# Will this change to a Trainium2 kernel pass its check?

The kernel runs 3 model parts in a row (falcon3, mt5d, qwen306) on the 8 cores of one Trainium2 chip. It is written with Tile and Bass and kept as a source tree under src/, which a build step joins into one file. The check builds it, runs it in the instruction-level simulator with the race detector on, and compares the outputs with a reference. The source before the change passes.

## The change

~~~diff
--- a/src/common/consts.py
+++ b/src/common/consts.py
@@ -49,34 +49,35 @@
     def col(self, name):
         lo, hi = self.at[name]
         return self.cols[:, lo:hi]
+    def load_vector(self, k, batch, name, n, how):
+        lo, hi = self.at[name]
+        src = k.ins[name]
+        if how == "half":
+            for h in (0, 64):
+                batch.load(self.raw, self.raw[h:h + 64, lo:hi], src.rearrange("o p -> p o"))
+        elif how == "pairs":
+            batch.load(self.raw, self.raw[:, lo:hi].rearrange("p (c m) -> p c m", m=2), src.rearrange("(c p m) -> p c m", p=128, m=2))
+        else:
+            batch.load(self.raw, self.raw[:, lo:hi], src.rearrange(how, p=128))
     def load_first(self, k):
-        load, ins = k.small.load, k.ins
-        ident = load(self.ident_f, self.ident_f[:], self.tables["ident_f"][:, :])
-        cols = []
-        for name, n, how in COLS:
-            lo, hi = self.at[name]
-            if how == "half":
-                for h in (0, 64):
-                    cols.append(load(self.raw, self.raw[h:h + 64, lo:hi], ins[name].rearrange("o p -> p o")))
-            elif how == "pairs":
-                cols.append(load(self.raw, self.raw[:, lo:hi].rearrange("p (c m) -> p c m", m=2), ins[name].rearrange("(c p m) -> p c m", p=128, m=2)))
-            else:
-                cols.append(load(self.raw, self.raw[:, lo:hi], ins[name].rearrange(how, p=128)))
-            if name == "falcon3_g_m":
-                first = list(cols)
-        k.V.wait(ident)
+        b = k.batch[0]
+        b.load(self.ident_f, self.ident_f[:], self.tables["ident_f"][:, :])
+        for name, n, how in COLS[:2]:
+            self.load_vector(k, b, name, n, how)
+        k.V.wait(b.close())
         self.ident_in = k.V.up(k.dve.tensor_copy(self.ident[:], self.ident_f[:]))
-        k.V.wait(*first)
         self.gain_in = k.V.up(k.dve.tensor_copy(self.cols[:, 0:18], self.raw[:, 0:18]))
-        self.rest = cols
     def load_rest(self, k):
-        load = k.small.load
+        b = k.batch[2]
         for n in ("causal", "turn", "pair"):
-            load(getattr(self, n), getattr(self, n)[:], self.tables[n][:, :])
-        load(self.key_at, self.key_at[:], self.tables["key_at"][:, :].to_broadcast([128, 192]))
-        load(self.core, self.core[:], self.tables["core"][ds(k.rank, 1), :, :].rearrange("c p n -> (c p) n"))
+            b.load(getattr(self, n), getattr(self, n)[:], self.tables[n][:, :])
+        b.load(self.key_at, self.key_at[:], self.tables["key_at"][:, :].to_broadcast([128, 192]))
+        b.load(self.core, self.core[:], self.tables["core"][ds(k.rank, 1), :, :].rearrange("c p n -> (c p) n"))
+        for name, n, how in COLS[2:]:
+            self.load_vector(k, b, name, n, how)
+        self.rest_in = b.close()
     def finish(self, k):
-        k.V.wait(*self.rest)
+        k.V.wait(self.rest_in)
         k.V.up(k.dve.tensor_copy(self.cols[:, 18:56], self.raw[:, 18:56]))
     def fill(self, k):
         k.pool.memset(self.ones_f[:], 1.0)
--- a/src/common/kernel.py
+++ b/src/common/kernel.py
@@ -2,7 +2,7 @@
 from concourse import mybir
 from src.common.arena import BF16, Arena
 from src.common.lines import Line
-from src.common.stream import Stream
+from src.common.stream import Batch, Stream
 ACT = mybir.ActivationFunctionType
 ALU = mybir.AluOpType
 X = mybir.AxisListType.X
@@ -17,8 +17,8 @@
         self.pe, self.act, self.dve, self.pool, self.sp = nc.tensor, nc.scalar, nc.vector, nc.gpsimd, nc.sync
         self.arena = Arena(nc)
         self.bank = self.arena.bank
-        self.w = Stream(self, self.S, "w")
-        self.small = Stream(self, self.A, "c", 4)
+        self.w = Stream(self)
+        self.batch = [Batch(self, f"c{i}") for i in range(3)]
         self.y0_all = nc.dram_tensor("y0_all", [256, 2048], BF16)
         self.y1_all = nc.dram_tensor("y1_all", [192, 768], BF16)
         self.tail_all = nc.dram_tensor("tail_all", [256, 384], BF16)
--- a/src/common/stream.py
+++ b/src/common/stream.py
@@ -1,12 +1,12 @@
 from src.common.lines import Counter
-DEPTH = 6
+DEPTH = 4
 class Stream:
-    def __init__(self, k, line, name, depth=DEPTH):
-        self.k, self.line = k, line
-        self.slots = [Counter(k, f"{name}{i}") for i in range(depth)]
+    def __init__(self, k):
+        self.k, self.line = k, k.S
+        self.slots = [Counter(k, f"w{i}") for i in range(DEPTH)]
         self.i = 0
     def load(self, tensor, dst, src):
-        slot = self.slots[self.i % len(self.slots)]
+        slot = self.slots[self.i % DEPTH]
         self.i += 1
         self.line.wait((slot, slot.n))
         mark = slot.up(self.line.eng.dma_start(out=dst, in_=src), 16)
@@ -14,4 +14,14 @@
         return mark
     def hold(self, *marks):
         self.line.wait(*marks)
+class Batch:
+    def __init__(self, k, name):
+        self.k, self.count, self.tensors = k, Counter(k, name), {}
+    def load(self, tensor, dst, src):
+        self.count.up(self.k.act.dma_start(out=dst, in_=src), 16)
+        self.tensors[id(tensor)] = tensor
+    def close(self):
+        mark = (self.count, self.count.n)
+        self.k.section.finish(mark, *self.tensors.values())
+        return mark
 
--- a/src/falcon3/attention.py
+++ b/src/falcon3/attention.py
@@ -48,5 +48,5 @@
     k.section.finish(mixed(k, 1, p.rows[1]), p.mix[1])
     k.section.uses(p.p[1], p.pT[1], p.v, k.bank[3], k.bank[5], k.c.ident)
 def send(k, t):
-    k.x.gather(k.f.mix_all[:, t], k.f.mix[t][:], "R p f -> S p R f")
+    k.x.gather(k.f.mix_all[t][:], k.f.mix[t][:], "R p f -> S p R f")
 
--- a/src/falcon3/ffn.py
+++ b/src/falcon3/ffn.py
@@ -5,25 +5,16 @@
     p, c = k.f, k.c
     b = k.bank[7 - t]
     col = p.small[:, 12 + t:13 + t]
-    mm = k.P.up(k.pe.matmul(b[:, 256 + t:257 + t], p.ssq_all[:, t, :], c.ones_f[0:8, 0:1], start=True, stop=True))
-    ready = norms.rsqrt(k, col, b[:, 256 + t:257 + t], DIM, mm)
+    mm = k.P.up(k.pe.matmul(b[:, 256:257], p.ssq_all[:, 128 * t:128 * t + 128], c.ones_f[0:8, 0:1], start=True, stop=True))
+    ready = norms.rsqrt(k, col, b[:, 256:257], DIM, mm)
     return norms.across(k, p.rbc[:, 128 * t:128 * t + 128], col, p.diag2, b, t, ready)
-def columns(p, tokens, j):
-    c, m = j // 2, j % 2
-    if tokens < 2:
-        return p.x1_all[:, tokens, c, 128 * m:128 * m + 128]
-    return p.x1_all[:, :, c, 128 * m:128 * m + 128]
-def gate_up(k, m, tokens, lo, hi, bank):
+def gate_up(k, m, t, group):
     p = k.f
-    b = k.bank[bank]
-    at, n = (128 * tokens, 128) if tokens < 2 else (0, 256)
     for i, w in enumerate((p.gate[m // 4], p.up[m // 4])):
-        for j in (*range(lo, hi, 2), *range(lo + 1, hi, 2)):
-            out = b[:, 256 * i + at:256 * i + at + n]
-            if tokens == 2:
-                out = out.rearrange("p (t n) -> p t n", t=2)
-            mm = k.pe.matmul(out, w[:, j, 128 * (m % 4):128 * (m % 4) + 128], columns(p, tokens, j),
-                             start=i == 0 and j == 0 and tokens != 1, stop=j == 15, skip_group_check=True)
+        out = k.bank[m][:, 256 * i + 128 * t:256 * i + 128 * t + 128]
+        for j in (*range(8 * group, 8 * group + 8, 2), *range(8 * group + 1, 8 * group + 8, 2)):
+            mm = k.pe.matmul(out, w[:, j, 128 * (m % 4):128 * (m % 4) + 128], p.x1_all[t][:, j // 2, 128 * (j % 2):128 * (j % 2) + 128],
+                             start=i == 0 and j == 0 and t == 0, stop=j == 15, skip_group_check=True)
     return mm
 def unit(k, m, bank, full, rows):
     p = k.f
@@ -40,26 +31,30 @@
     k.V.wait(th_in)
     k.V.wait(k.V.up(k.dve.scalar_tensor_tensor(th[:], th[:], 1.0, g[:, 0, :], ALU.add, ALU.mult)))
     return k.V.up(k.dve.scalar_tensor_tensor(p.hid[:, m, :], th[:], 0.5, g[:, 1, :], ALU.mult, ALU.mult))
+def tiles(k, h, rows):
+    p = k.f
+    for t in range(2):
+        for m in range(4 * h, 4 * h + 4):
+            mm = gate_up(k, m, t, 0)
+            if h == 0 and t == 1 and m == 0:
+                p.started = k.P.up(mm)
+        if h == 0:
+            rows.append(factors(k, t))
+    for m in range(4 * h, 4 * h + 4):
+        gate_up(k, m, 0, 1)
+        full = k.P.up(gate_up(k, m, 1, 1))
+        scaled, th = unit(k, m, m, full, rows)
+        p.bank_free[m] = scaled
+        p.ths.append(th)
+        if m:
+            p.hid_in.append(close(k, m - 1, p.ths[m - 1]))
+    return full
 def run(k):
     p = k.f
-    for m in range(4):
-        gate_up(k, m, 0, 0, 8, m)
-    rows = [factors(k, 0)]
-    for m in range(4):
-        gate_up(k, m, 1, 0, 8, m)
-    rows.append(factors(k, 1))
-    p.hid_in, ths, p.bank_free = [], [], {}
-    for m in range(8):
-        if m < 4:
-            full = p.half_done = k.P.up(gate_up(k, m, 2, 8, 16, m))
-        else:
-            k.P.wait(*rows)
-            full = k.P.up(gate_up(k, m, 2, 0, 16, m))
-        scaled, th = unit(k, m, m, full, rows)
-        p.bank_free[m] = scaled
-        ths.append(th)
-        if m:
-            p.hid_in.append(close(k, m - 1, ths[m - 1]))
-    p.hid_in.append(close(k, 7, ths[7]))
-    k.section.uses(*p.gate, *p.up, p.x1_all, p.ssq_all, p.small, p.rbc, p.diag2, *p.glu, *p.th, p.hid, *k.bank, k.c.ones_f, k.c.ident_f, k.c.eps)
+    p.hid_in, p.ths, p.bank_free, rows = [], [], {}, []
+    p.half_done = tiles(k, 0, rows)
+    k.P.wait(*rows)
+    tiles(k, 1, rows)
+    p.hid_in.append(close(k, 7, p.ths[7]))
+    k.section.uses(*p.gate, *p.up, *p.x1_all, p.ssq_all, p.small, p.rbc, p.diag2, *p.glu, *p.th, p.hid, *k.bank, k.c.ones_f, k.c.ident_f, k.c.eps)
 
--- a/src/falcon3/front.py
+++ b/src/falcon3/front.py
@@ -38,7 +38,7 @@
     for t, bank in enumerate((7, 2)):
         rows = norms.across(k, p.rbc[:, 128 * t:128 * t + 128], p.small[:, t:t + 1], p.diag, k.bank[bank], t, p.factors_in)
     b = k.bank[3].bitcast(BF16)
-    k.P.wait(*p.turn_in, p.xT_in[7])
+    k.P.wait(p.first_in, p.xT_in[7])
     for i, src in enumerate((p.cos_rows, p.sin_rows)):
         for t in range(2):
             full = k.pe.transpose(b[:, 256 * i + 128 * t:256 * i + 128 * t + 128], src[:, t, :], c.ident[:])
--- a/src/falcon3/load.py
+++ b/src/falcon3/load.py
@@ -1,5 +1,4 @@
 from src.common.kernel import ds
-CONST = ("falcon3_cos", "falcon3_sin")
 def x(k):
     src = k.ins["falcon3_x"].rearrange("(t p) d -> p t d", p=128)
     p = k.f
@@ -15,27 +14,25 @@
         for h in range(2):
             for n in names:
                 p.w_in[n].append(paired(k, getattr(p, "w" + n), "falcon3_w_" + n, 4 * h, 4 * h + 4))
-def turn_rows(k):
-    p = k.f
-    p.turn_in = [k.small.load(dst, dst[:], k.ins[name].rearrange("(t p) d -> p t d", p=128))
-                 for dst, name in ((p.cos_rows, "falcon3_cos"), (p.sin_rows, "falcon3_sin"))]
-def own_columns(k):
-    p = k.f
+def first(k):
+    p, b = k.f, k.batch[1]
+    for dst, name in ((p.cos_rows, "falcon3_cos"), (p.sin_rows, "falcon3_sin")):
+        b.load(dst, dst[:], k.ins[name].rearrange("(t p) d -> p t d", p=128))
     own = k.ins["falcon3_x"][:, ds(k.rank * 256, 256)]
-    p.own_in = k.small.load(p.x_own, p.x_own[:], own.rearrange("(t p) d -> p t d", p=128))
+    b.load(p.x_own, p.x_own[:], own.rearrange("(t p) d -> p t d", p=128))
+    p.first_in = b.close()
 def wo(k):
-    paired(k, k.f.wo, "falcon3_w_o", 0, 8)
-def gate_up(k, h, groups=1):
-    p = k.f
-    n = 8 // groups
-    for g in range(groups):
-        for tensor, name in ((p.gate[h], "falcon3_w_gate"), (p.up[h], "falcon3_w_up")):
-            src = k.ins[name].rearrange("(c p m) n -> p c m n", p=128, m=2)
-            dst = tensor[:].rearrange("p (c m) n -> p c m n", m=2)
-            for m in range(2):
-                k.w.load(tensor, dst[:, n * g:n * g + n, m, :], src[:, n * g:n * g + n, m, 512 * h:512 * h + 512])
+    for h in range(2):
+        paired(k, k.f.wo, "falcon3_w_o", 4 * h, 4 * h + 4)
+def gate_up(k, h, group):
+    p, c = k.f, slice(4 * group, 4 * group + 4)
+    for tensor, name in ((p.gate[h], "falcon3_w_gate"), (p.up[h], "falcon3_w_up")):
+        src = k.ins[name].rearrange("(c p m) n -> p c m n", p=128, m=2)
+        dst = tensor[:].rearrange("p (c m) n -> p c m n", m=2)
+        for m in range(2):
+            k.w.load(tensor, dst[:, c, m, :], src[:, c, m, 512 * h:512 * h + 512])
 def down(k):
     src = k.ins["falcon3_w_down"].rearrange("(k p) n -> p k n", p=128)
-    for lo, hi in ((0, 768), (768, 1408), (1408, 2048)):
-        k.w.load(k.f.down, k.f.down[:, :, lo:hi], src[:, :, lo:hi])
+    for j in range(8):
+        k.w.load(k.f.down, k.f.down[:, j, :], src[:, j, :])
 
--- a/src/falcon3/plan.py
+++ b/src/falcon3/plan.py
@@ -15,10 +15,10 @@
             self.up.append(B.take(f"f_up{h}", [128, 16, 512], BF16, (F_FRONT, last)))
         self.down = a.region("C").take("f_down", [128, 8, 2048], BF16, (F_FRONT, M_QKV))
         E = a.region("E")
-        self.mix_all = E.take("f_mix_all", [128, 2, 8, 256], BF16, (F_ATT, F_WO2))
-        self.x1_all = E.take("f_x1_all", [128, 2, 8, 256], BF16, (F_WO, F_FFN2))
+        self.mix_all = [E.take(f"f_mix_all{t}", [128, 8, 256], BF16, (F_ATT, F_WO2)) for t in range(2)]
+        self.x1_all = [E.take(f"f_x1_all{t}", [128, 8, 256], BF16, (F_WO, F_FFN2)) for t in range(2)]
         self.x1_own = E.take("f_x1_own", [128, 8, 64], BF16, (F_WO2, M_SELF))
-        self.ssq_all = E.take("f_ssq_all", [8, 2, 128], F32, (F_WO, F_FFN))
+        self.ssq_all = E.take("f_ssq_all", [8, 256], F32, (F_WO, F_FFN))
         self.part_in = a.region("E", 0).take("f_part_in", [128, 8, 512], BF16, (F_DOWN, M_SELF))
         self.part = a.region("E", 8).take("f_part", [128, 8, 512], BF16, (F_DOWN, M_QKV))
         self.junk = a.region("E", 8).take("f_junk", [128, 2048], BF16, EARLY)
@@ -39,7 +39,7 @@
         self.x1g = [W.take(f"f_x1g{t}", [128, 256], BF16, (F_WO, F_FFN)) for t in range(2)]
         self.sq = [W.take(f"f_sq{t}", [128, 256], BF16, (F_WO, F_WO2)) for t in range(2)]
         self.x1b = W.take("f_x1b", [128, 8, 64], BF16, (F_WO, F_FFN))
-        self.ssq = [W.take(f"f_ssq{t}", [1, 128], F32, (F_WO, F_FFN)) for t in range(2)]
+        self.ssq = W.take("f_ssq", [1, 256], F32, (F_WO, F_FFN))
         self.diag2 = W.take("f_diag2", [128, 2, 128], F32, (F_WO, F_FFN))
         T = a.region("S", 16, 5)
         self.s = [T.take(f"f_s{t}", [128, 256], F32, (F_ATT, F_ATT)) for t in range(2)]
--- a/src/falcon3/wo.py
+++ b/src/falcon3/wo.py
@@ -5,7 +5,7 @@
 def own_x(k):
     p = k.f
     b = k.bank[6].bitcast(BF16)
-    k.P.wait(p.v_in, p.own_in)
+    k.P.wait(p.v_in, p.first_in)
     for m in range(2):
         for t in range(2):
             full = k.pe.transpose(b[:, 256 * m + 128 * t:256 * m + 128 * t + 128], p.x_own[:, t, pairs(m)], k.c.ident[:])
@@ -17,26 +17,29 @@
     b = k.bank[t]
     for m in range(2):
         for j in range(16):
-            mm = k.pe.matmul(b[:, 128 * m:128 * m + 128], p.wo[:, j, pairs(m)], p.mix_all[:, t, j // 2, 128 * (j % 2):128 * (j % 2) + 128],
+            mm = k.pe.matmul(b[:, 128 * m:128 * m + 128], p.wo[:, j, pairs(m)], p.mix_all[t][:, j // 2, 128 * (j % 2):128 * (j % 2) + 128],
                              start=j == 0 and m == 0, stop=j == 15, skip_group_check=True)
     half = slice(128 * t, 128 * t + 128)
     k.V.wait(k.P.up(mm))
-    x1 = k.V.up(k.dve.tensor_tensor(p.x1f[t][:], b[:, 0:256].rearrange("p (m n) -> p m n", m=2), p.x_ownT[:, :, half], ALU.add))
-    p.x1_in = x1
-    k.A.wait(x1)
-    sq = k.A.up(k.act.activation(p.sq[t][:], p.x1f[t][:].rearrange("p m n -> p (m n)"), ACT.Square))
+    p.x1_in = k.V.up(k.dve.tensor_tensor(p.x1f[t][:], b[:, 0:256].rearrange("p (m n) -> p m n", m=2), p.x_ownT[:, :, half], ALU.add))
     gain = c.col("falcon3_g_m").unsqueeze(2).to_broadcast([128, 2, 128])
-    k.V.wait(x1)
+    k.V.wait(p.x1_in)
     gained = k.V.up(k.dve.tensor_tensor(p.x1g[t][:].rearrange("p (m n) -> p m n", m=2), p.x1f[t][:], gain, ALU.mult))
-    k.P.wait(sq)
-    for m in range(2):
-        mm = k.pe.matmul(k.bank[2 + t][0:1, 0:128], c.ones[:, 0:1], p.sq[t][:, 128 * m:128 * m + 128], start=m == 0, stop=m == 1)
+    k.A.wait(p.x1_in)
+    p.sq_in = k.A.up(k.act.activation(p.sq[t][:], p.x1f[t][:].rearrange("p m n -> p (m n)"), ACT.Square))
+    k.section.finish(gained, p.x1g[t])
+    k.section.uses(p.wo, p.mix_all[t], p.x1f[t], p.sq[t], p.x_ownT, b, c.cols)
+def squares(k):
+    p = k.f
+    b = k.bank[2]
+    k.P.wait(p.sq_in)
+    for t in range(2):
+        for m in range(2):
+            mm = k.pe.matmul(b[0:1, 128 * t:128 * t + 128], k.c.ones[:, 0:1], p.sq[t][:, 128 * m:128 * m + 128],
+                             start=t == 0 and m == 0, stop=m == 1, skip_group_check=True)
     k.A.wait(k.P.up(mm))
-    ssq = k.A.up(k.act.copy(p.ssq[t][:], k.bank[2 + t][0:1, 0:128]))
-    s = k.section
-    s.finish(gained, p.x1g[t])
-    s.finish(ssq, p.ssq[t])
-    s.uses(p.wo, p.mix_all, p.x1f[t], p.sq[t], p.x_ownT, k.bank[t], k.bank[2 + t], c.cols, c.ones)
+    k.section.finish(k.A.up(k.act.copy(p.ssq[:], b[0:1, 0:256])), p.ssq)
+    k.section.uses(*p.sq, b, k.c.ones)
 def residual(k):
     p = k.f
     dst = p.x1b[:].rearrange("p s (m n) -> p m s n", m=2)
@@ -48,9 +51,9 @@
     k.section.finish(k.G.up(last), p.x1b)
     k.section.uses(*p.x1f)
 def send(k, t):
-    p = k.f
-    k.x.gather(p.x1_all[:, t], p.x1g[t][:], "R p f -> S p R f")
-    k.x.gather(p.ssq_all[:, t], p.ssq[t][:], "R p f -> S (R p) f")
+    k.x.gather(k.f.x1_all[t][:], k.f.x1g[t][:], "R p f -> S p R f")
+def send_squares(k):
+    k.x.gather(k.f.ssq_all[:], k.f.ssq[:], "R p f -> S (R p) f")
 def send_residual(k):
     k.x.scatter(k.f.x1_own[:], k.f.x1b[:], "R p S f -> S p R f")
 
--- a/src/mt5d/load.py
+++ b/src/mt5d/load.py
@@ -4,20 +4,25 @@
     k.w.load(p.mem, p.mem[0:32, 1, :], ins["mt5d_mem"][128:160, :])
     plain(k, p.wck, "w_ck")
     plain(k, p.wcv, "w_cv")
-def plain(k, dst, name):
-    k.w.load(dst, dst[:], k.ins["mt5d_" + name].rearrange("(k p) n -> p k n", p=128))
-def paired(k, dst, name):
+def plain(k, dst, name, pieces=1):
+    src = k.ins["mt5d_" + name].rearrange("(k p) n -> p k n", p=128)
+    n = dst.shape[1] // pieces
+    for i in range(pieces):
+        k.w.load(dst, dst[:, n * i:n * i + n], src[:, n * i:n * i + n])
+def paired(k, dst, name, pieces=1):
     src = k.ins["mt5d_" + name].rearrange("(c p m) n -> p c (m n)", p=128, m=2)
-    k.w.load(dst, dst[:].rearrange("p (c m) n -> p c (m n)", m=2), src)
+    n = 3 // pieces
+    for i in range(pieces):
+        k.w.load(dst, dst[:].rearrange("p (c m) n -> p c (m n)", m=2)[:, n * i:n * i + n], src[:, n * i:n * i + n])
 def first(k):
     for n in ("q", "k", "v"):
-        paired(k, getattr(k.m, "w" + n), "w_" + n)
+        paired(k, getattr(k.m, "w" + n), "w_" + n, 3)
 def second(k):
-    plain(k, k.m.wo, "w_o")
-    paired(k, k.m.wcq, "w_cq")
+    plain(k, k.m.wo, "w_o", 3)
+    paired(k, k.m.wcq, "w_cq", 3)
 def third(k):
     p = k.m
-    plain(k, p.wco, "w_co")
+    plain(k, p.wco, "w_co", 3)
     paired(k, p.gate, "w_gate")
     paired(k, p.up, "w_up")
     plain(k, p.down, "w_down")
--- a/src/qwen306/load.py
+++ b/src/qwen306/load.py
@@ -3,7 +3,7 @@
     k.w.load(dst, dst[:].rearrange("p (c m) n -> p c (m n)", m=2), src)
 def past(k, dst, name):
     src = k.ins[name].rearrange("b o (t p) d -> p (b o t) d", p=128)
-    return [k.w.load(dst, dst[:, 4 * h:4 * h + 4].rearrange("p b t d -> p (b t) d"), src[:, 16 * h:16 * h + 16, :]) for h in range(4)]
+    return [k.w.load(dst, dst[:, 2 * h:2 * h + 2].rearrange("p b t d -> p (b t) d"), src[:, 8 * h:8 * h + 8, :]) for h in range(8)]
 def keys(k):
     past(k, k.q.k_rows, "qwen306_k_past")
 def front(k):
--- a/src/schedule.py
+++ b/src/schedule.py
@@ -9,41 +9,45 @@
 def falcon3(k):
     with Section(k):
         k.c.fill(k)
-        k.rank = k.act.partition_id()
         load.x(k)
         k.c.load_first(k)
-        load.turn_rows(k)
-        load.own_columns(k)
+        k.rank = k.act.partition_id()
+        load.first(k)
         k.c.load_rest(k)
         load.qkv(k)
         load.wo(k)
-        load.gate_up(k, 0, 2)
-        load.gate_up(k, 1)
-        load.down(k)
+        load.gate_up(k, 0, 0)
         front.run(k)
+        k.c.finish(k)
         attention.first(k)
         wo.own_x(k)
-        k.c.finish(k)
         k.section.uses(*k.c.all, k.c.raw)
     attention.send(k, 0)
     with Section(k):
         attention.second(k)
-        m_load.first(k)
-        m_load.memory(k)
     attention.send(k, 1)
     for t in range(2):
         with Section(k):
             wo.run(k, t)
-            if t:
-                wo.residual(k)
         wo.send(k, t)
+    with Section(k):
+        wo.squares(k)
+        wo.residual(k)
+    wo.send_squares(k)
     wo.send_residual(k)
     with Section(k):
         ffn.run(k)
         down.product(k, range(6))
+        k.w.hold(k.f.started)
+        load.gate_up(k, 0, 1)
+        load.gate_up(k, 1, 0)
+        load.gate_up(k, 1, 1)
+        load.down(k)
+        m_load.first(k)
         m_load.second(k)
         k.w.hold(k.f.half_done)
         m_load.third(k)
+        m_load.memory(k)
     down.send(k, 0, 6)
 def mt5d(k):
     p = k.m
@@ -132,7 +136,7 @@
     m.norm = Columns(k, 6, 32, 768, m.sq, m.hg, m.r)
     q.norm = Columns(k, 8, 16, 1024, q.sq, q.hg, q.r)
     k.turner = cache.Turner(k)
-    into = (f.mix_all, f.x1_all, f.ssq_all, f.x1_own, f.part_in, m.k_all, *m.v_all, m.ck_all, m.cv_all, m.h_all, m.part_in, m.next_in, q.sum1, q.sum2)
+    into = (*f.mix_all, *f.x1_all, f.ssq_all, f.x1_own, f.part_in, m.k_all, *m.v_all, m.ck_all, m.cv_all, m.h_all, m.part_in, m.next_in, q.sum1, q.sum2)
     k.x = Exchange(k, 22, [t[:] for t in into] + [t[:, :] for t in (k.y0_all, k.y1_all, k.tail_all)])
     with tc.manual_schedule():
         falcon3(k)
~~~

## Review

The change reworks constant loads, weight queues and the ffn order, and src/schedule.py holds the order that it edits. In which order do sections, loads and exchanges follow one another in src/schedule.py before the change?

~~~text
$ cat -n src/schedule.py | sed -n '1,80p'
1	from src.common.consts import Consts
2	from src.common.exchange import Exchange
3	from src.common.kernel import Kernel
4	from src.common.lines import Section
5	from src.common.norms import Columns
6	from src.falcon3 import attention, down, ffn, front, load, plan, reduce, wo
7	from src.mt5d import attention as m_attention, cross, ffn as m_ffn, load as m_load, memory, out, plan as m_plan, qkv, reduce as m_reduce
8	from src.qwen306 import attention as q_attention, cache, ffn as q_ffn, load as q_load, plan as q_plan, qkv as q_qkv
9	def falcon3(k):
10	    with Section(k):
11	        k.c.fill(k)
12	        k.rank = k.act.partition_id()
13	        load.x(k)
14	        k.c.load_first(k)
15	        load.turn_rows(k)
16	        load.own_columns(k)
17	        k.c.load_rest(k)
18	        load.qkv(k)
19	        load.wo(k)
20	        load.gate_up(k, 0, 2)
21	        load.gate_up(k, 1)
22	        load.down(k)
23	        front.run(k)
24	        attention.first(k)
25	        wo.own_x(k)
26	        k.c.finish(k)
27	        k.section.uses(*k.c.all, k.c.raw)
28	    attention.send(k, 0)
29	    with Section(k):
30	        attention.second(k)
31	        m_load.first(k)
32	        m_load.memory(k)
33	    attention.send(k, 1)
34	    for t in range(2):
35	        with Section(k):
36	            wo.run(k, t)
37	            if t:
38	                wo.residual(k)
39	        wo.send(k, t)
40	    wo.send_residual(k)
41	    with Section(k):
42	        ffn.run(k)
43	        down.product(k, range(6))
44	        m_load.second(k)
45	        k.w.hold(k.f.half_done)
46	        m_load.third(k)
47	    down.send(k, 0, 6)
48	def mt5d(k):
49	    p = k.m
50	    with Section(k):
51	        q_load.keys(k)
52	        down.product(k, range(6, 11))
53	        memory.turn(k)
54	        qkv.begin(k, reduce.add_up(k, 0, 6, 4, k.V))
55	        qkv.mask(k)
56	        down.product(k, (11, 12))
57	        h = p.norm.end(k.bank[5], p.h[:])
58	        k.section.uses(p.h)
59	        free = qkv.keys_values(k, h)
60	    qkv.send(k)
61	    with Section(k):
62	        qkv.query(k, p.wq, h, 4)
63	        down.product(k, (13, 14, 15))
64	    down.send(k, 6, 16, block=True)
65	    with Section(k):
66	        memory.project(k, free)
67	        q_load.values(k)
68	        q_load.front(k)
69	    memory.send(k)
70	    memory.tail(k)
71	    with Section(k):
72	        b = reduce.add_up(k, 6, 16, 4, k.A)
73	        reduce.rows(k, (0, 1), (b,))
74	    reduce.send(k)
75	    reduce.store(k)
76	    with Section(k):
77	        m_attention.run(k)
78	        out.add_to_x(k, p.wo, 7)
79	        p.norm.begin(p.x[:], "mt5d_g_c", p.x_in)
80	        h = p.norm.end(k.bank[0], p.h[:])
~~~

src/schedule.py line 4 imports Section from src/common/lines.py, which likely defines Counter, Line and the section used by loads. How do up, wait and finish tie increments to tiles there?

~~~text
$ cat -n src/common/lines.py | sed -n '1,42p'
1	class Counter:
2	    def __init__(self, k, name):
3	        self.sem, self.n, self.base = k.tc.alloc_semaphore(name), 0, 0
4	        k.counters.append(self)
5	    def up(self, ins, by=1):
6	        ins.then_inc(self.sem, by)
7	        self.n += by
8	        return self, self.n
9	class Line(Counter):
10	    def __init__(self, k, eng, name):
11	        super().__init__(k, name)
12	        self.eng, self.seen = eng, {}
13	    def wait(self, *marks):
14	        for m in marks:
15	            if m is None:
16	                continue
17	            who, n = m
18	            if n > who.base and n > self.seen.get(who, 0):
19	                self.eng.wait_ge(who.sem, n - who.base)
20	                self.seen[who] = n
21	class Section:
22	    def __init__(self, k):
23	        self.k, self.done, self.rest = k, {}, {}
24	    def __enter__(self):
25	        for c in self.k.counters:
26	            c.base = c.n
27	        self.body = self.k.tc.tile_critical(done=self.done)
28	        self.body.__enter__()
29	        self.k.section = self
30	        return self
31	    def finish(self, mark, *tensors):
32	        who, n = mark
33	        self.done.setdefault((who.sem, n - who.base), []).extend(t[:] for t in tensors)
34	    def uses(self, *tensors):
35	        self.rest.update({id(t): t for t in tensors})
36	    def __exit__(self, *exc):
37	        if exc[0] is None:
38	            for c in self.k.counters:
39	                if c.n > c.base:
40	                    self.finish((c, c.n), *(self.rest.values() if isinstance(c, Line) else ()))
41	        self.k.section = None
42	        return self.body.__exit__(*exc)
~~~

src/common/lines.py lines 24 to 42 showed that counters are rebased for each section and that finish records semaphore values with tiles. It also showed that marks from an earlier section are skipped by the test on base at line 18. What does src/falcon3/ffn.py wait for, tile by tile, before the change?

~~~text
$ cat -n src/falcon3/ffn.py | sed -n '1,64p'
1	from src.common import norms
2	from src.common.kernel import ACT, ALU
3	from src.falcon3.config import DIM
4	def factors(k, t):
5	    p, c = k.f, k.c
6	    b = k.bank[7 - t]
7	    col = p.small[:, 12 + t:13 + t]
8	    mm = k.P.up(k.pe.matmul(b[:, 256 + t:257 + t], p.ssq_all[:, t, :], c.ones_f[0:8, 0:1], start=True, stop=True))
9	    ready = norms.rsqrt(k, col, b[:, 256 + t:257 + t], DIM, mm)
10	    return norms.across(k, p.rbc[:, 128 * t:128 * t + 128], col, p.diag2, b, t, ready)
11	def columns(p, tokens, j):
12	    c, m = j // 2, j % 2
13	    if tokens < 2:
14	        return p.x1_all[:, tokens, c, 128 * m:128 * m + 128]
15	    return p.x1_all[:, :, c, 128 * m:128 * m + 128]
16	def gate_up(k, m, tokens, lo, hi, bank):
17	    p = k.f
18	    b = k.bank[bank]
19	    at, n = (128 * tokens, 128) if tokens < 2 else (0, 256)
20	    for i, w in enumerate((p.gate[m // 4], p.up[m // 4])):
21	        for j in (*range(lo, hi, 2), *range(lo + 1, hi, 2)):
22	            out = b[:, 256 * i + at:256 * i + at + n]
23	            if tokens == 2:
24	                out = out.rearrange("p (t n) -> p t n", t=2)
25	            mm = k.pe.matmul(out, w[:, j, 128 * (m % 4):128 * (m % 4) + 128], columns(p, tokens, j),
26	                             start=i == 0 and j == 0 and tokens != 1, stop=j == 15, skip_group_check=True)
27	    return mm
28	def unit(k, m, bank, full, rows):
29	    p = k.f
30	    g, th = p.glu[m % 2], p.th[m % 2]
31	    last = p.hid_in[m - 2] if m >= 2 else None
32	    k.V.wait(full, *rows, last)
33	    scaled = k.V.up(k.dve.tensor_tensor(g[:], k.bank[bank][:].rearrange("p (i n) -> p i n", i=2),
34	                                        p.rbc[:].unsqueeze(1).to_broadcast([128, 2, 256]), ALU.mult))
35	    k.A.wait(scaled, last)
36	    return scaled, k.A.up(k.act.activation(th[:], g[:, 0, :], ACT.Tanh, scale=0.5))
37	def close(k, m, th_in):
38	    p = k.f
39	    g, th = p.glu[m % 2], p.th[m % 2]
40	    k.V.wait(th_in)
41	    k.V.wait(k.V.up(k.dve.scalar_tensor_tensor(th[:], th[:], 1.0, g[:, 0, :], ALU.add, ALU.mult)))
42	    return k.V.up(k.dve.scalar_tensor_tensor(p.hid[:, m, :], th[:], 0.5, g[:, 1, :], ALU.mult, ALU.mult))
43	def run(k):
44	    p = k.f
45	    for m in range(4):
46	        gate_up(k, m, 0, 0, 8, m)
47	    rows = [factors(k, 0)]
48	    for m in range(4):
49	        gate_up(k, m, 1, 0, 8, m)
50	    rows.append(factors(k, 1))
51	    p.hid_in, ths, p.bank_free = [], [], {}
52	    for m in range(8):
53	        if m < 4:
54	            full = p.half_done = k.P.up(gate_up(k, m, 2, 8, 16, m))
55	        else:
56	            k.P.wait(*rows)
57	            full = k.P.up(gate_up(k, m, 2, 0, 16, m))
58	        scaled, th = unit(k, m, m, full, rows)
59	        p.bank_free[m] = scaled
60	        ths.append(th)
61	        if m:
62	            p.hid_in.append(close(k, m - 1, ths[m - 1]))
63	    p.hid_in.append(close(k, 7, ths[7]))
64	    k.section.uses(*p.gate, *p.up, p.x1_all, p.ssq_all, p.small, p.rbc, p.diag2, *p.glu, *p.th, p.hid, *k.bank, k.c.ones_f, k.c.ident_f, k.c.eps)
~~~

The section code showed that uses only attaches tiles to Line counters at exit. Which regions and stage ranges does src/falcon3/plan.py give the tiles that the change splits or joins?

~~~text
$ cat -n src/falcon3/plan.py | sed -n '1,53p'
1	from src.common.arena import BF16, F32
2	from src.common.stages import F_ATT, F_DOWN, F_DOWN2, F_FFN, F_FFN2, F_FRONT, F_WO, F_WO2, M_QKV, M_SELF
3	EARLY = (F_FRONT, F_FRONT)
4	class Plan:
5	    def __init__(self, a):
6	        A = a.region("A")
7	        self.x_rows = A.take("f_x_rows", [128, 2, 2048], BF16, EARLY)
8	        self.xT = A.take("f_xT", [128, 16, 256], BF16, EARLY)
9	        self.wq, self.wk, self.wv = (A.take(f"f_w{n}", [128, 16, 256], BF16, EARLY) for n in "qkv")
10	        self.wo = A.take("f_wo", [128, 16, 256], BF16, (F_FRONT, F_WO2))
11	        self.gate, self.up = [], []
12	        for h, last in ((0, F_FFN), (1, F_FFN2)):
13	            B = a.region(f"B{h}")
14	            self.gate.append(B.take(f"f_gate{h}", [128, 16, 512], BF16, (F_FRONT, last)))
15	            self.up.append(B.take(f"f_up{h}", [128, 16, 512], BF16, (F_FRONT, last)))
16	        self.down = a.region("C").take("f_down", [128, 8, 2048], BF16, (F_FRONT, M_QKV))
17	        E = a.region("E")
18	        self.mix_all = E.take("f_mix_all", [128, 2, 8, 256], BF16, (F_ATT, F_WO2))
19	        self.x1_all = E.take("f_x1_all", [128, 2, 8, 256], BF16, (F_WO, F_FFN2))
20	        self.x1_own = E.take("f_x1_own", [128, 8, 64], BF16, (F_WO2, M_SELF))
21	        self.ssq_all = E.take("f_ssq_all", [8, 2, 128], F32, (F_WO, F_FFN))
22	        self.part_in = a.region("E", 0).take("f_part_in", [128, 8, 512], BF16, (F_DOWN, M_SELF))
23	        self.part = a.region("E", 8).take("f_part", [128, 8, 512], BF16, (F_DOWN, M_QKV))
24	        self.junk = a.region("E", 8).take("f_junk", [128, 2048], BF16, EARLY)
25	        S = a.region("S", 0, 8)
26	        self.q, self.k, self.v = (S.take(f"f_{n}", [128, 2, 256], BF16, (F_FRONT, F_ATT)) for n in "qkv")
27	        self.mix = [S.take(f"f_mix{t}", [128, 256], BF16, (F_ATT, F_WO2)) for t in range(2)]
28	        self.x_own = S.take("f_x_own", [128, 2, 256], BF16, (F_FRONT, F_WO2))
29	        self.x_ownT = S.take("f_x_ownT", [128, 2, 256], BF16, (F_FRONT, F_WO2))
30	        self.rbc = S.take("f_rbc", [128, 256], F32, (F_FRONT, F_FFN2))
31	        self.small = S.take("f_small", [128, 16], F32, (F_FRONT, F_FFN))
32	        F = a.region("S", 8, 8)
33	        self.t1, self.t2 = (F.take(f"f_t{i}", [128, 2, 256], F32, EARLY) for i in (1, 2))
34	        self.cos, self.sin = (F.take(f"f_{n}", [128, 256], F32, EARLY) for n in ("cos", "sin"))
35	        self.cos_rows, self.sin_rows = (F.take(f"f_{n}_rows", [128, 2, 128], BF16, EARLY) for n in ("cos", "sin"))
36	        self.diag = F.take("f_diag", [128, 2, 128], F32, EARLY)
37	        W = a.region("S", 8, 8)
38	        self.x1f = [W.take(f"f_x1f{t}", [128, 2, 128], F32, (F_WO, F_FFN)) for t in range(2)]
39	        self.x1g = [W.take(f"f_x1g{t}", [128, 256], BF16, (F_WO, F_FFN)) for t in range(2)]
40	        self.sq = [W.take(f"f_sq{t}", [128, 256], BF16, (F_WO, F_WO2)) for t in range(2)]
41	        self.x1b = W.take("f_x1b", [128, 8, 64], BF16, (F_WO, F_FFN))
42	        self.ssq = [W.take(f"f_ssq{t}", [1, 128], F32, (F_WO, F_FFN)) for t in range(2)]
43	        self.diag2 = W.take("f_diag2", [128, 2, 128], F32, (F_WO, F_FFN))
44	        T = a.region("S", 16, 5)
45	        self.s = [T.take(f"f_s{t}", [128, 256], F32, (F_ATT, F_ATT)) for t in range(2)]
46	        self.p = [T.take(f"f_p{t}", [128, 256], BF16, (F_ATT, F_ATT)) for t in range(2)]
47	        self.pT = [T.take(f"f_pT{t}", [128, 2, 128], BF16, (F_ATT, F_ATT)) for t in range(2)]
48	        self.hid = a.region("S", 0).take("f_hid", [128, 8, 256], BF16, (F_FFN, M_QKV))
49	        self.th = [a.region("S", 4 + t).take(f"f_th{t}", [128, 256], F32, (F_FFN, F_FFN2)) for t in range(2)]
50	        self.glu = [a.region("S", 16 + 2 * t).take(f"f_glu{t}", [128, 2, 256], F32, (F_FFN, F_FFN2)) for t in range(2)]
51	        Y = a.region("S", 8, 5)
52	        self.y0T = Y.take("f_y0T", [128, 16, 32], BF16, (F_DOWN, M_SELF))
53	        self.y0r = Y.take("f_y0r", [32, 2048], BF16, (F_DOWN, M_SELF))
~~~

src/falcon3/ffn.py has no wait for a weight load, and the change loads down, gate 1, up 1 and the second group of gate 0 and up 0 in that section. Hazards so far: unwaited weight reads, batch counts, moved tiles. Hazard one depends on what follows the gate and up products in the same section, as the change also moves the load of down there. Does src/falcon3/down.py wait for any load before it reads down?

~~~text
$ cat -n src/falcon3/down.py | sed -n '1,23p'
1	from src.common.tokens import pairs
2	def product(k, tiles, after=None):
3	    p = k.f
4	    moved = []
5	    for i in tiles:
6	        b = k.bank[i % 4]
7	        k.P.wait(p.bank_free[i % 4])
8	        for j in range(8):
9	            k.P.wait(p.hid_in[j])
10	            mm = k.pe.matmul(b[:, 0:256], p.down[:, j, pairs(i)], p.hid[:, j, :], start=j == 0, stop=j == 7)
11	        full = k.P.up(mm)
12	        line, copy = (k.V, k.dve.tensor_copy) if i % 2 else (k.A, k.act.copy)
13	        line.wait(full)
14	        for at, n in ((0, 24), (24, 8)):
15	            src = b[:, 8 * at:8 * at + 8 * n].rearrange("p (s n) -> p s n", s=8)
16	            last = copy(p.part[:, :, 32 * i + at:32 * i + at + n], src)
17	        p.bank_free[i % 4] = line.up(last)
18	        moved.append(p.bank_free[i % 4])
19	    k.section.uses(p.down, p.hid, p.part, *(k.bank[i % 4] for i in tiles))
20	    return moved
21	def send(k, lo, hi, block=False):
22	    p = k.f
23	    k.x.scatter(p.part_in[:, :, 32 * lo:32 * hi], p.part[:, :, 32 * lo:32 * hi], "R p S f -> S p R f", block)
~~~

src/falcon3/down.py lines 7 to 10 wait only on banks and hid, not on down. Hazard one also turns on what load records with the section. What do lines of src/common/stream.py outside the hunk do with each mark?

~~~text
$ cat -n src/common/stream.py | sed -n '1,16p'
1	from src.common.lines import Counter
2	DEPTH = 6
3	class Stream:
4	    def __init__(self, k, line, name, depth=DEPTH):
5	        self.k, self.line = k, line
6	        self.slots = [Counter(k, f"{name}{i}") for i in range(depth)]
7	        self.i = 0
8	    def load(self, tensor, dst, src):
9	        slot = self.slots[self.i % len(self.slots)]
10	        self.i += 1
11	        self.line.wait((slot, slot.n))
12	        mark = slot.up(self.line.eng.dma_start(out=dst, in_=src), 16)
13	        self.k.section.finish(mark, tensor)
14	        return mark
15	    def hold(self, *marks):
16	        self.line.wait(*marks)
~~~

src/common/lines.py line 27 opens each section as a tile_critical body, and ordering inside a body stays open. Which lines of docs describe what orders instructions inside such a body?

~~~text
$ grep -rnE 'tile_critical|critical section|critical body' docs
(library or docs, not printed)
~~~

The grep in docs pointed to docs/trainium-docs/programming-models/02-tile.md lines 118 to 140, and line 118 says a body is raw, with no waits added between its instructions. What do the following lines say about entry, exit and done?

~~~text
$ cat -n docs/trainium-docs/programming-models/02-tile.md | sed -n '114,172p'
(library or docs, not printed)
~~~

02-tile.md says that Tile adds no wait between the instructions of one body and that, with done=, an instruction of the body is held back until prior work on the tensors that it touches is over; ffn.py and down.py have no wait for a weight load. Does lib/concourse state a check on unwritten reads or a race report, and where?

~~~text
$ grep -rnE '[Uu]ninitialized|unwritten|race_detect|RaceDetect|race detector' lib/concourse
(library or docs, not printed)
~~~

The grep in lib listed lib/concourse/timeline_sim.py line 176 with the default True for check_uninitialized_reads. Whether a read of gate, up or down comes before or after its transfer has written the bytes likely decides between a bad read and a race. Gate 1 has its first load of the changed order in the section that reads it, so its bytes may be unwritten at the read. Which files of src/ place or write the bytes of f_gate, f_up and f_down, or fill them before the loads?

~~~text
$ grep -rnE 'slab|region\("(B0|B1|C)"|f"B\{|\.gate\b|\.up\[|\.down\[|memset|detect_race|started|w_in' src
src/schedule.py:98:        k.G.up(k.pool.memset(p.qpad[:], 0.0))
src/qwen306/plan.py:5:        B = a.region("B1")
src/qwen306/plan.py:8:        self.kT = a.region("C", 16).take("q_kT", [128, 16, 512], BF16, (M_SELF, Q_ATT))
src/qwen306/plan.py:10:        self.gate = D.take("q_gate", [128, 8, 384], BF16, (M_MID, Q_FFN))
src/qwen306/ffn.py:21:    k.A.wait(columns(k, b[0], p.gate, p.h, 3, 8, 16, plain))
src/qwen306/ffn.py:24:    k.section.uses(p.gate, p.up, p.h, p.g, p.hid, *b)
src/qwen306/load.py:17:    paired(k, p.gate, "w_gate")
src/qwen306/load.py:19:    k.w.load(p.down, p.down[:], ins["qwen306_w_down"].rearrange("(k p) n -> p k n", p=128))
src/common/arena.py:15:        self.slab = nc.alloc_sbuf_tensor("slab", [128, self.total], mybir.dt.uint8)
src/common/consts.py:82:        k.pool.memset(self.ones_f[:], 1.0)
src/common/consts.py:83:        k.pool.memset(self.ones[:], 1.0)
src/common/consts.py:84:        self.ones_in = k.G.up(k.pool.memset(self.eps[:], 1.0e-6))
src/mt5d/plan.py:14:        C = a.region("C")
src/mt5d/plan.py:21:        B = a.region("B0")
src/mt5d/plan.py:23:        self.gate = B.take("m_gate", [128, 6, 256], BF16, (F_FFN2, M_FFN))
src/mt5d/ffn.py:6:    for i, w in enumerate((p.gate, p.up)):
src/mt5d/ffn.py:23:                mm = k.pe.matmul(b[:, 192 * (i % 2):192 * (i % 2) + 192], p.down[:, j, pairs(i)], p.hid[:, j, :],
src/mt5d/ffn.py:37:    k.section.uses(p.gate, p.up, p.down, p.h_all, *p.g, p.hid, p.x, k.c.core, *k.bank[0:7])
src/mt5d/load.py:21:    paired(k, p.gate, "w_gate")
src/falcon3/down.py:10:            mm = k.pe.matmul(b[:, 0:256], p.down[:, j, pairs(i)], p.hid[:, j, :], start=j == 0, stop=j == 7)
src/falcon3/front.py:51:    k.P.wait(p.w_in[name][h])
src/falcon3/front.py:60:    k.P.wait(p.w_in["v"][h])
src/falcon3/plan.py:11:        self.gate, self.up = [], []
src/falcon3/plan.py:13:            B = a.region(f"B{h}")
src/falcon3/plan.py:14:            self.gate.append(B.take(f"f_gate{h}", [128, 16, 512], BF16, (F_FRONT, last)))
src/falcon3/plan.py:16:        self.down = a.region("C").take("f_down", [128, 8, 2048], BF16, (F_FRONT, M_QKV))
src/falcon3/ffn.py:20:    for i, w in enumerate((p.gate[m // 4], p.up[m // 4])):
src/falcon3/ffn.py:64:    k.section.uses(*p.gate, *p.up, p.x1_all, p.ssq_all, p.small, p.rbc, p.diag2, *p.glu, *p.th, p.hid, *k.bank, k.c.ones_f, k.c.ident_f, k.c.eps)
src/falcon3/load.py:13:    p.w_in = {"q": [], "k": [], "v": []}
src/falcon3/load.py:17:                p.w_in[n].append(paired(k, getattr(p, "w" + n), "falcon3_w_" + n, 4 * h, 4 * h + 4))
src/falcon3/load.py:32:        for tensor, name in ((p.gate[h], "falcon3_w_gate"), (p.up[h], "falcon3_w_up")):
src/falcon3/load.py:40:        k.w.load(k.f.down, k.f.down[:, :, lo:hi], src[:, :, lo:hi])
~~~

In src/ the sole writers found for f_gate, f_up and f_down are the loads in falcon3/load.py; front.py waits explicitly on w_in. The batch hazard must also be weighed: causal, x_own and the columns move from the stream k.small into batches. Which lines of src/falcon3/attention.py and wo.py read causal, or wait for loaded tiles, in the first section?

~~~text
$ grep -rnE 'causal|\.wait\(' src/falcon3
src/falcon3/down.py:7:        k.P.wait(p.bank_free[i % 4])
src/falcon3/down.py:9:            k.P.wait(p.hid_in[j])
src/falcon3/down.py:13:        line.wait(full)
src/falcon3/reduce.py:10:    line.wait(k.P.up(mm))
src/falcon3/reduce.py:16:    k.P.wait(*after)
src/falcon3/reduce.py:24:        line.wait(k.P.up(full))
src/falcon3/front.py:10:    k.P.wait(c.ident_in)
src/falcon3/front.py:13:        k.P.wait(*p.x_in[i // 4], p.xT_in[i - 4] if i >= 4 else None)
src/falcon3/front.py:19:            k.V.wait(full, c.gain_in)
src/falcon3/front.py:23:            k.A.wait(full, c.gain_in)
src/falcon3/front.py:30:    k.A.wait(k.c.ones_in)
src/falcon3/front.py:32:        k.A.wait(p.x_in[0][t], p.x_in[1][t], ssq)
src/falcon3/front.py:37:    k.P.wait(c.ones_in, p.xT_in[6])
src/falcon3/front.py:41:    k.P.wait(*p.turn_in, p.xT_in[7])
src/falcon3/front.py:45:    k.V.wait(k.P.up(full), rows)
src/falcon3/front.py:51:    k.P.wait(p.w_in[name][h])
src/falcon3/front.py:53:        k.P.wait(p.xT_in[j // 2])
src/falcon3/front.py:60:    k.P.wait(p.w_in["v"][h])
src/falcon3/front.py:69:    k.V.wait(full, p.turn_ready)
src/falcon3/front.py:72:    k.V.wait(both)
src/falcon3/front.py:75:    k.V.wait(done)
src/falcon3/front.py:89:    k.A.wait(project_v(k, 1))
src/falcon3/attention.py:8:    k.P.wait(p.q_in, p.k_in)
src/falcon3/attention.py:12:    k.V.wait(k.P.up(mm))
src/falcon3/attention.py:13:    k.V.wait(k.V.up(k.dve.tensor_tensor(p.s[t][:, 0:n], b[:, 0:n], c.causal[:, 256 - n:256], ALU.add)))
src/falcon3/attention.py:14:    k.V.wait(k.V.up(k.dve.reduce_max(m, p.s[t][:, 0:n], X)))
src/falcon3/attention.py:15:    k.A.wait(k.V.up(k.dve.tensor_scalar(m, m, -SCALE, None, ALU.mult)))
src/falcon3/attention.py:22:    k.V.wait(exps)
src/falcon3/attention.py:23:    k.V.wait(k.V.up(k.dve.reciprocal(r, r)))
src/falcon3/attention.py:28:    k.P.wait(rows)
src/falcon3/attention.py:31:    k.V.wait(k.P.up(full))
src/falcon3/attention.py:33:    k.P.wait(turned, p.v_in)
src/falcon3/attention.py:38:    k.A.wait(k.P.up(mm))
src/falcon3/ffn.py:32:    k.V.wait(full, *rows, last)
src/falcon3/ffn.py:35:    k.A.wait(scaled, last)
src/falcon3/ffn.py:40:    k.V.wait(th_in)
src/falcon3/ffn.py:41:    k.V.wait(k.V.up(k.dve.scalar_tensor_tensor(th[:], th[:], 1.0, g[:, 0, :], ALU.add, ALU.mult)))
src/falcon3/ffn.py:56:            k.P.wait(*rows)
src/falcon3/wo.py:8:    k.P.wait(p.v_in, p.own_in)
src/falcon3/wo.py:12:    k.A.wait(k.P.up(full))
(46 lines in all)
~~~

attention.py line 13 reads causal on V, after the moved finish. The gate, up and down reads stay without a wait for their loads, which likely makes a data race the result, with a bad read as the open alternative. What does the check report?

## Verdict

1. The change moves load.gate_up(k, 0, 1), load.gate_up(k, 1, 0), load.gate_up(k, 1, 1) and load.down into the section that runs ffn.run and down.product.
2. Before, schedule.py lines 20 to 22 loaded them in the first section; Stream.load passed each mark to section.finish, and Tile made the later section wait.
3. Tile adds no wait between instructions of one body (02-tile.md); with done=, an instruction of the body is held back until prior work on the tensors that it touches is over. The new gate_up has no P.wait on a load, Stream.load's returned marks are dropped, and down.py lines 7 to 10 wait on bank_free and hid_in. By contrast front.py lines 51 and 60 wait on w_in.
4. hold(started) only delays S until the PE has finished the first group for m 0, t 1. The transfers then run while the PE goes on to group 1 of gate 0 and to gate 1 and down. These reads and the DMA writes are unordered: this likely fires.
5. Batch counts: each closes before its wait, so partial sums cannot meet it: closed. Causal is read on V (attention.py line 13) after the moved finish: closed.
6. Region E: ssq_all keeps its bytes in each row: 2 x 128 x 4 = 256 x 4: closed.
7. Open: some reads likely meet unwritten bytes first, which would show as a bad read. The first unordered read likely comes with its DMA already issued, so a data race weighs most.

Forecast: data race.

## The check

~~~text
tile_stack_falcon3_mt5d_qwen306.py: 40 modules, 1517 lines
E   concourse.bass_interp.WorkerRaceCondition: Worker process crashed during simulation: 1 (exit code 1), 2 (exit code 1), 3 (exit code 1), 4 (exit code 1), 5 (exit code 1), 6 (exit code 1), 7 (exit code 1), 8 (exit code 1)
E   Worker 1 raised bass_rust.RaceCondition: Single-core race (core 0)
E   READ(timed_kernel/f_gate0_112) without proper synchronization with prior op WRITE(timed_kernel/f_gate0_112) that updates w0 to 80, but this READ only waited on w0 >= 64. The prior op is SDMA packets on HWDGE queue of SP (qSPDynamicHW) engines 0,1,2,3,4,5,6,7,8,9,10,11,12,13,14,15 (#16 on engine 0).
E   Prior Instruction I-1437 :  SP DMACopy wait:S[w0]>=64 out=[dt.bfloat16@timed_kernel/f_gate0_112_set+4096:[[8192, 128], [1024, 4], [1, 512]]] in=[dt.bfloat16@falcon3_w_gate_set+1048576:[[2048, 128], [262144, 4], [1, 512]]] queue=qSPDynamicHW mode=Copy oob_is_err=True cce_op=AluOpType.bypass single_packet=False ant_dge_precooked=True  update:S[w0]+=16 layer=timed_kernel
E   Current Instruction I-902 :  PE Matmult out=[dt.float32@bank0_set:[[512, 128], [1, 128]]] in=[dt.bfloat16@timed_kernel/f_x1_all0_119_set+1024:[[2048, 128], [1, 128]], dt.bfloat16@timed_kernel/f_gate0_112_set+4096:[[8192, 128], [1, 128]]] start_tensor_calc=False stop_tensor_calc=False tile_size=(128, 128) tile_position=(0, 0)  layer=timed_kernel
E   Prior WRITE AP: PhysicalAccessPattern(ap=[[8192, 128], [1024, 4], [1, 512]], offset=4096, dtype=dt.bfloat16, dynamic_ap_info=None, memref='timed_kernel/f_gate0_112', memsetref='timed_kernel/f_gate0_112_set', shape_register=None, bass_ap=None)
E   Current READ AP: PhysicalAccessPattern(ap=[[8192, 128], [1, 128]], offset=4096, dtype=dt.bfloat16, dynamic_ap_info=None, memref='timed_kernel/f_gate0_112', memsetref='timed_kernel/f_gate0_112_set', shape_register=None, bass_ap=None)
E   Shadow view of prior WRITE:587
E   Shadow view of current READ:598
E   Prior Instruction Traceback:
E     File "test_sim_stack_falcon3_mt5d_qwen306.py", line 1161, in test_tile_stack_falcon3_mt5d_qwen306
E       _rtest()
E     File "test_sim_stack_falcon3_mt5d_qwen306.py", line 867, in test_tile_stack_falcon3_mt5d_qwen306
E       _ret = tile_stack_falcon3_mt5d_qwen306_kernel(tc, ins, outs)
E     File "src/main.py:6, in tile_stack_falcon3_mt5d_qwen306_kernel
E       schedule__run(tc, ins, outs)
E     File "src/schedule.py:142, in schedule__run
E       schedule__falcon3(k)
E     File "src/schedule.py:42, in schedule__falcon3
E       falcon3_load__gate_up(k, 0, 1)
E     File "src/falcon3/load.py:33, in falcon3_load__gate_up
E       k.w.load(tensor, dst[:, c, m, :], src[:, c, m, 512 * h:512 * h + 512])
E     File "src/common/stream.py:12, in load
E       mark = slot.up(self.line.eng.dma_start(out=dst, in_=src), 16)
E   Current Instruction Traceback:
E     File "test_sim_stack_falcon3_mt5d_qwen306.py", line 1161, in test_tile_stack_falcon3_mt5d_qwen306
E       _rtest()
E     File "test_sim_stack_falcon3_mt5d_qwen306.py", line 867, in test_tile_stack_falcon3_mt5d_qwen306
E       _ret = tile_stack_falcon3_mt5d_qwen306_kernel(tc, ins, outs)
E     File "src/main.py:6, in tile_stack_falcon3_mt5d_qwen306_kernel
E       schedule__run(tc, ins, outs)
E     File "src/schedule.py:142, in schedule__run
E       schedule__falcon3(k)
E     File "src/schedule.py:39, in schedule__falcon3
E       falcon3_ffn__run(k)
E     File "src/falcon3/ffn.py:55, in falcon3_ffn__run
E       p.half_done = falcon3_ffn__tiles(k, 0, rows)
E     File "src/falcon3/ffn.py:44, in falcon3_ffn__tiles
E       falcon3_ffn__gate_up(k, m, 0, 1)
E     File "src/falcon3/ffn.py:16, in falcon3_ffn__gate_up
E       mm = k.pe.matmul(out, w[:, j, 128 * (m % 4):128 * (m % 4) + 128], p.x1_all[t][:, j // 2, 128 * (j % 2):128 * (j % 2) + 128],
E   caused by RuntimeError: in instruction I-902: OpDebugInfo(OpDebugInfoData { op_name: None, tensorizer_id: None, filename: Some("tile_stack_falcon3_mt5d_qwen306.py"), lineno: Some(393), bass_funcname: Some("falcon3_ffn__gate_up"), kernel_name: Some("test_tile_stack_falcon3_mt5d_qwen306:timed_kernel"), 
E   (The other workers' errors are in this exception's `raised`, and on stderr.)
1 failed
~~~

## Finding the cause

The check answered with a RaceCondition: the PE read of f_gate0 waited on w0 >= 64, while the DMA of load.gate_up(k, 0, 1) brings w0 to 80. How do lines 1 to 60 of the changed src/falcon3/ffn.py stand, so that waits can be placed?

~~~text
$ cat -n src/falcon3/ffn.py | sed -n '1,60p'
1	from src.common import norms
2	from src.common.kernel import ACT, ALU
3	from src.falcon3.config import DIM
4	def factors(k, t):
5	    p, c = k.f, k.c
6	    b = k.bank[7 - t]
7	    col = p.small[:, 12 + t:13 + t]
8	    mm = k.P.up(k.pe.matmul(b[:, 256:257], p.ssq_all[:, 128 * t:128 * t + 128], c.ones_f[0:8, 0:1], start=True, stop=True))
9	    ready = norms.rsqrt(k, col, b[:, 256:257], DIM, mm)
10	    return norms.across(k, p.rbc[:, 128 * t:128 * t + 128], col, p.diag2, b, t, ready)
11	def gate_up(k, m, t, group):
12	    p = k.f
13	    for i, w in enumerate((p.gate[m // 4], p.up[m // 4])):
14	        out = k.bank[m][:, 256 * i + 128 * t:256 * i + 128 * t + 128]
15	        for j in (*range(8 * group, 8 * group + 8, 2), *range(8 * group + 1, 8 * group + 8, 2)):
16	            mm = k.pe.matmul(out, w[:, j, 128 * (m % 4):128 * (m % 4) + 128], p.x1_all[t][:, j // 2, 128 * (j % 2):128 * (j % 2) + 128],
17	                             start=i == 0 and j == 0 and t == 0, stop=j == 15, skip_group_check=True)
18	    return mm
19	def unit(k, m, bank, full, rows):
20	    p = k.f
21	    g, th = p.glu[m % 2], p.th[m % 2]
22	    last = p.hid_in[m - 2] if m >= 2 else None
23	    k.V.wait(full, *rows, last)
24	    scaled = k.V.up(k.dve.tensor_tensor(g[:], k.bank[bank][:].rearrange("p (i n) -> p i n", i=2),
25	                                        p.rbc[:].unsqueeze(1).to_broadcast([128, 2, 256]), ALU.mult))
26	    k.A.wait(scaled, last)
27	    return scaled, k.A.up(k.act.activation(th[:], g[:, 0, :], ACT.Tanh, scale=0.5))
28	def close(k, m, th_in):
29	    p = k.f
30	    g, th = p.glu[m % 2], p.th[m % 2]
31	    k.V.wait(th_in)
32	    k.V.wait(k.V.up(k.dve.scalar_tensor_tensor(th[:], th[:], 1.0, g[:, 0, :], ALU.add, ALU.mult)))
33	    return k.V.up(k.dve.scalar_tensor_tensor(p.hid[:, m, :], th[:], 0.5, g[:, 1, :], ALU.mult, ALU.mult))
34	def tiles(k, h, rows):
35	    p = k.f
36	    for t in range(2):
37	        for m in range(4 * h, 4 * h + 4):
38	            mm = gate_up(k, m, t, 0)
39	            if h == 0 and t == 1 and m == 0:
40	                p.started = k.P.up(mm)
41	        if h == 0:
42	            rows.append(factors(k, t))
43	    for m in range(4 * h, 4 * h + 4):
44	        gate_up(k, m, 0, 1)
45	        full = k.P.up(gate_up(k, m, 1, 1))
46	        scaled, th = unit(k, m, m, full, rows)
47	        p.bank_free[m] = scaled
48	        p.ths.append(th)
49	        if m:
50	            p.hid_in.append(close(k, m - 1, p.ths[m - 1]))
51	    return full
52	def run(k):
53	    p = k.f
54	    p.hid_in, p.ths, p.bank_free, rows = [], [], {}, []
55	    p.half_done = tiles(k, 0, rows)
56	    k.P.wait(*rows)
57	    tiles(k, 1, rows)
58	    p.hid_in.append(close(k, 7, p.ths[7]))
59	    k.section.uses(*p.gate, *p.up, *p.x1_all, p.ssq_all, p.small, p.rbc, p.diag2, *p.glu, *p.th, p.hid, *k.bank, k.c.ones_f, k.c.ident_f, k.c.eps)
~~~

The traceback goes through src/falcon3/load.py line 33, whose mark is dropped. How do the changed lines of that file read, with gate_up and down?

~~~text
$ cat -n src/falcon3/load.py | sed -n '1,40p'
1	from src.common.kernel import ds
2	def x(k):
3	    src = k.ins["falcon3_x"].rearrange("(t p) d -> p t d", p=128)
4	    p = k.f
5	    p.x_in = [[k.w.load(p.x_rows, p.x_rows[:, t, 1024 * h:1024 * h + 1024], src[:, t, 1024 * h:1024 * h + 1024]) for t in range(2)] for h in range(2)]
6	def paired(k, tensor, name, lo, hi):
7	    src = k.ins[name].rearrange("(c p m) n -> p c (m n)", p=128, m=2)
8	    dst = tensor[:].rearrange("p (c m) n -> p c (m n)", m=2)
9	    return k.w.load(tensor, dst[:, lo:hi], src[:, lo:hi])
10	def qkv(k):
11	    p = k.f
12	    p.w_in = {"q": [], "k": [], "v": []}
13	    for names in ("qk", "v"):
14	        for h in range(2):
15	            for n in names:
16	                p.w_in[n].append(paired(k, getattr(p, "w" + n), "falcon3_w_" + n, 4 * h, 4 * h + 4))
17	def first(k):
18	    p, b = k.f, k.batch[1]
19	    for dst, name in ((p.cos_rows, "falcon3_cos"), (p.sin_rows, "falcon3_sin")):
20	        b.load(dst, dst[:], k.ins[name].rearrange("(t p) d -> p t d", p=128))
21	    own = k.ins["falcon3_x"][:, ds(k.rank * 256, 256)]
22	    b.load(p.x_own, p.x_own[:], own.rearrange("(t p) d -> p t d", p=128))
23	    p.first_in = b.close()
24	def wo(k):
25	    for h in range(2):
26	        paired(k, k.f.wo, "falcon3_w_o", 4 * h, 4 * h + 4)
27	def gate_up(k, h, group):
28	    p, c = k.f, slice(4 * group, 4 * group + 4)
29	    for tensor, name in ((p.gate[h], "falcon3_w_gate"), (p.up[h], "falcon3_w_up")):
30	        src = k.ins[name].rearrange("(c p m) n -> p c m n", p=128, m=2)
31	        dst = tensor[:].rearrange("p (c m) n -> p c m n", m=2)
32	        for m in range(2):
33	            k.w.load(tensor, dst[:, c, m, :], src[:, c, m, 512 * h:512 * h + 512])
34	def down(k):
35	    src = k.ins["falcon3_w_down"].rearrange("(k p) n -> p k n", p=128)
36	    for j in range(8):
37	        k.w.load(k.f.down, k.f.down[:, j, :], src[:, j, :])
~~~

The traceback names schedule lines 39 and 42, so the products are emitted ahead of the loads whose marks they need. How do lines 9 to 52 of the changed src/schedule.py read?

~~~text
$ cat -n src/schedule.py | sed -n '9,60p'
9	def falcon3(k):
10	    with Section(k):
11	        k.c.fill(k)
12	        load.x(k)
13	        k.c.load_first(k)
14	        k.rank = k.act.partition_id()
15	        load.first(k)
16	        k.c.load_rest(k)
17	        load.qkv(k)
18	        load.wo(k)
19	        load.gate_up(k, 0, 0)
20	        front.run(k)
21	        k.c.finish(k)
22	        attention.first(k)
23	        wo.own_x(k)
24	        k.section.uses(*k.c.all, k.c.raw)
25	    attention.send(k, 0)
26	    with Section(k):
27	        attention.second(k)
28	    attention.send(k, 1)
29	    for t in range(2):
30	        with Section(k):
31	            wo.run(k, t)
32	        wo.send(k, t)
33	    with Section(k):
34	        wo.squares(k)
35	        wo.residual(k)
36	    wo.send_squares(k)
37	    wo.send_residual(k)
38	    with Section(k):
39	        ffn.run(k)
40	        down.product(k, range(6))
41	        k.w.hold(k.f.started)
42	        load.gate_up(k, 0, 1)
43	        load.gate_up(k, 1, 0)
44	        load.gate_up(k, 1, 1)
45	        load.down(k)
46	        m_load.first(k)
47	        m_load.second(k)
48	        k.w.hold(k.f.half_done)
49	        m_load.third(k)
50	        m_load.memory(k)
51	    down.send(k, 0, 6)
52	def mt5d(k):
53	    p = k.m
54	    with Section(k):
55	        q_load.keys(k)
56	        down.product(k, range(6, 11))
57	        memory.turn(k)
58	        qkv.begin(k, reduce.add_up(k, 0, 6, 4, k.V))
59	        qkv.mask(k)
60	        down.product(k, (11, 12))
~~~

The loads moved with memory and mt5d weights must still be ordered for their readers once the gate waits are in. What marks or waits does src/mt5d/memory.py use for mem, wck and wcv?

~~~text
$ cat -n src/mt5d/memory.py | sed -n '1,45p'
1	from src.common.arena import BF16
2	def turn(k):
3	    p, c = k.m, k.c
4	    p.memT_in = []
5	    for t, n, bank, line, copy in ((0, 128, 7, k.V, k.dve.tensor_copy), (1, 32, 6, k.A, k.act.copy)):
6	        b = k.bank[bank].bitcast(BF16)
7	        for j in range(6):
8	            full = k.pe.transpose(b[:, n * j:n * j + n], p.mem[0:n, t, 128 * j:128 * j + 128], c.ident[0:n, 0:n])
9	        line.wait(k.P.up(full))
10	        p.memT_in.append(line.up(copy(p.memT[:, :, 128 * t:128 * t + n], b[:, 0:6 * n].rearrange("p (j n) -> p j n", j=6))))
11	    k.section.uses(p.mem, p.memT, c.ident, k.bank[6], k.bank[7])
12	def project(k, free):
13	    p = k.m
14	    k.P.wait(*free)
15	    b = k.bank[6]
16	    for m in range(3):
17	        for j in range(6):
18	            mm = k.pe.matmul(b[:, 160 * m:160 * m + 160], p.wck[:, j, 128 * m:128 * m + 128], p.memT[:, j, :],
19	                             start=m == 0 and j == 0, stop=j == 5, skip_group_check=True)
20	    k.V.wait(k.P.up(mm))
21	    done = [k.V.up(k.dve.tensor_copy(p.ck[:], b[:, 0:480].rearrange("p (m n) -> p m n", m=3)))]
22	    for t, n, dst, bank in ((0, 128, p.cv, 7), (1, 32, p.cv2, 5)):
23	        b = k.bank[bank]
24	        for j in range(6):
25	            mm = k.pe.matmul(b[0:n, 0:384], p.memT[:, j, 128 * t:128 * t + n], p.wcv[:, j, :], start=j == 0, stop=j == 5)
26	        k.A.wait(k.P.up(mm))
27	        done.append(k.A.up(k.act.copy(dst[:], b[0:n, 0:384])))
28	    k.section.uses(p.wck, p.wcv, p.memT, p.ck, p.cv, p.cv2, k.bank[5], k.bank[6], k.bank[7])
29	    return done
30	def send(k):
31	    p = k.m
32	    k.x.gather(p.ck_all[:], p.ck[:].rearrange("p m n -> p (m n)"), "R p f -> S p R f")
33	    k.x.gather(p.cv_all[:], p.cv[:], "R p f -> S p R f")
34	    k.x.gather(k.tail_all[:, :], p.cv2[:], "R p f -> S (R p) f")
35	def tail(k):
36	    p = k.m
37	    k.sp.dma_start(out=p.cv_tail[:].rearrange("p (a f) -> p a f", a=2), in_=k.tail_all[:, :].rearrange("(a p) f -> p a f", a=2))
38	def keys(k, h, lo, hi):
39	    m, i = h // 2, h % 2
40	    a, j = m // 3, m % 3
41	    return k.m.ck_all[64 * i:64 * i + 64, 4 * a:4 * a + 4, 160 * j + lo:160 * j + hi]
42	def values(k, h, tile):
43	    if tile == 4:
44	        return k.m.cv_tail[:, 64 * h:64 * h + 64]
45	    return k.m.cv_all[:, 4 * (h // 6) + tile, 64 * (h % 6):64 * (h % 6) + 64]
~~~

The residual now stands in a section behind both runs of wo, so its reads of x1f matter for a second fault. How does the changed src/falcon3/wo.py wait there and in squares?

~~~text
$ cat -n src/falcon3/wo.py | sed -n '1,60p'
1	from src.common.arena import BF16
2	from src.common.kernel import ACT, ALU
3	from src.common.tokens import pairs
4	SPREAD = ((0, 0, 120, 0, 0, 24), (0, 120, 8, 5, 0, 8), (1, 0, 16, 5, 8, 16), (1, 16, 48, 6, 0, 24), (1, 64, 64, 0, 24, 8))
5	def own_x(k):
6	    p = k.f
7	    b = k.bank[6].bitcast(BF16)
8	    k.P.wait(p.v_in, p.first_in)
9	    for m in range(2):
10	        for t in range(2):
11	            full = k.pe.transpose(b[:, 256 * m + 128 * t:256 * m + 128 * t + 128], p.x_own[:, t, pairs(m)], k.c.ident[:])
12	    k.A.wait(k.P.up(full))
13	    k.A.up(k.act.copy(p.x_ownT[:], b[:, 0:512].rearrange("p (m n) -> p m n", m=2)))
14	    k.section.uses(p.x_own, p.x_ownT)
15	def run(k, t):
16	    p, c = k.f, k.c
17	    b = k.bank[t]
18	    for m in range(2):
19	        for j in range(16):
20	            mm = k.pe.matmul(b[:, 128 * m:128 * m + 128], p.wo[:, j, pairs(m)], p.mix_all[t][:, j // 2, 128 * (j % 2):128 * (j % 2) + 128],
21	                             start=j == 0 and m == 0, stop=j == 15, skip_group_check=True)
22	    half = slice(128 * t, 128 * t + 128)
23	    k.V.wait(k.P.up(mm))
24	    p.x1_in = k.V.up(k.dve.tensor_tensor(p.x1f[t][:], b[:, 0:256].rearrange("p (m n) -> p m n", m=2), p.x_ownT[:, :, half], ALU.add))
25	    gain = c.col("falcon3_g_m").unsqueeze(2).to_broadcast([128, 2, 128])
26	    k.V.wait(p.x1_in)
27	    gained = k.V.up(k.dve.tensor_tensor(p.x1g[t][:].rearrange("p (m n) -> p m n", m=2), p.x1f[t][:], gain, ALU.mult))
28	    k.A.wait(p.x1_in)
29	    p.sq_in = k.A.up(k.act.activation(p.sq[t][:], p.x1f[t][:].rearrange("p m n -> p (m n)"), ACT.Square))
30	    k.section.finish(gained, p.x1g[t])
31	    k.section.uses(p.wo, p.mix_all[t], p.x1f[t], p.sq[t], p.x_ownT, b, c.cols)
32	def squares(k):
33	    p = k.f
34	    b = k.bank[2]
35	    k.P.wait(p.sq_in)
36	    for t in range(2):
37	        for m in range(2):
38	            mm = k.pe.matmul(b[0:1, 128 * t:128 * t + 128], k.c.ones[:, 0:1], p.sq[t][:, 128 * m:128 * m + 128],
39	                             start=t == 0 and m == 0, stop=m == 1, skip_group_check=True)
40	    k.A.wait(k.P.up(mm))
41	    k.section.finish(k.A.up(k.act.copy(p.ssq[:], b[0:1, 0:256])), p.ssq)
42	    k.section.uses(*p.sq, b, k.c.ones)
43	def residual(k):
44	    p = k.f
45	    dst = p.x1b[:].rearrange("p s (m n) -> p m s n", m=2)
46	    k.G.wait(p.x1_in)
47	    for t, lo, n, s, at, w in SPREAD:
48	        for m in range(2):
49	            src = p.x1f[t][:, m, lo:lo + n].rearrange("p (s n) -> p s n", n=w)
50	            last = k.pool.tensor_copy(dst[:, m, s:s + n // w, at:at + w], src)
51	    k.section.finish(k.G.up(last), p.x1b)
52	    k.section.uses(*p.x1f)
53	def send(k, t):
54	    k.x.gather(k.f.x1_all[t][:], k.f.x1g[t][:], "R p f -> S p R f")
55	def send_squares(k):
56	    k.x.gather(k.f.ssq_all[:], k.f.ssq[:], "R p f -> S (R p) f")
57	def send_residual(k):
58	    k.x.scatter(k.f.x1_own[:], k.f.x1b[:], "R p S f -> S p R f")
~~~

memory.py holds no wait on mem, wck or wcv, and residual in wo.py reads x1f in a section after its writers, so section edges order those. Do lines in src/ still use names the change removed, or index marks of the split past loads?

~~~text
$ grep -rnE 'k\.small|turn_in|own_in|half_done|gate_in|down_in|values\(k\)|past\(|ffn\.run|started' src
src/schedule.py:39:        ffn.run(k)
src/schedule.py:41:        k.w.hold(k.f.started)
src/schedule.py:48:        k.w.hold(k.f.half_done)
src/schedule.py:71:        q_load.values(k)
src/schedule.py:97:        m_ffn.run(k)
src/qwen306/load.py:4:def past(k, dst, name):
src/qwen306/load.py:8:    past(k, k.q.k_rows, "qwen306_k_past")
src/qwen306/load.py:12:def values(k):
src/qwen306/load.py:13:    past(k, k.q.v_past, "qwen306_v_past")
src/falcon3/ffn.py:40:                p.started = k.P.up(mm)
src/falcon3/ffn.py:55:    p.half_done = tiles(k, 0, rows)
~~~

The split past loads in qwen306 return 8 marks where they returned 4, so their users decide whether a second fault waits behind the first. What do lines 1 to 19 of src/qwen306/load.py return?

~~~text
$ cat -n src/qwen306/load.py | sed -n '1,19p'
1	def paired(k, dst, name):
2	    src = k.ins["qwen306_" + name].rearrange("(c p m) n -> p c (m n)", p=128, m=2)
3	    k.w.load(dst, dst[:].rearrange("p (c m) n -> p c (m n)", m=2), src)
4	def past(k, dst, name):
5	    src = k.ins[name].rearrange("b o (t p) d -> p (b o t) d", p=128)
6	    return [k.w.load(dst, dst[:, 2 * h:2 * h + 2].rearrange("p b t d -> p (b t) d"), src[:, 8 * h:8 * h + 8, :]) for h in range(8)]
7	def keys(k):
8	    past(k, k.q.k_rows, "qwen306_k_past")
9	def front(k):
10	    for n in ("q", "k", "v"):
11	        paired(k, getattr(k.q, "w" + n), "w_" + n)
12	def values(k):
13	    past(k, k.q.v_past, "qwen306_v_past")
14	def rest(k):
15	    p, ins = k.q, k.ins
16	    k.w.load(p.wo, p.wo[:], ins["qwen306_w_o"].rearrange("(k p) n -> p k n", p=128))
17	    paired(k, p.gate, "w_gate")
18	    paired(k, p.up, "w_up")
19	    k.w.load(p.down, p.down[:], ins["qwen306_w_down"].rearrange("(k p) n -> p k n", p=128))
~~~

keys and values drop the marks that past returns; the past rows of keys are turned likely in src/qwen306/cache.py. How does that file wait for the loaded rows?

~~~text
$ cat -n src/qwen306/cache.py | sed -n '1,18p'
1	from src.common.arena import BF16
2	class Turner:
3	    def __init__(self, k):
4	        self.next = 0
5	    def run(self, k, count, banks):
6	        p, free = k.q, {}
7	        for i in range(count):
8	            b, bank = self.next, banks[i % len(banks)]
9	            self.next += 1
10	            ps = k.bank[bank].bitcast(BF16)
11	            k.P.wait(free.get(bank))
12	            for t in range(4):
13	                full = k.pe.transpose(ps[:, 128 * t:128 * t + 128], p.k_rows[:, b, t, :], k.c.ident[:])
14	            line, copy = (k.A, k.act.copy) if b % 5 in (1, 3) else (k.V, k.dve.tensor_copy)
15	            line.wait(k.P.up(full))
16	            free[bank] = line.up(copy(p.kT[:, b, :], ps[:, 0:512]))
17	        k.section.uses(p.k_rows, p.kT, k.c.ident, *(k.bank[i] for i in banks))
18	        return list(free.values())
~~~

The qwen306 past loads drop their marks and their tiles are read in other sections, so those lines showed no further fault there. The marks of gate, up and down are to be kept and waited on, with the loads emitted between the first group and the rest. Does that clear the race on f_gate0?

The message names a PE matmul of ffn.gate_up (ffn.py line 16, called from line 44 for group 1) that reads f_gate0 with w0 >= 64 waited, while the SP transfer of load.gate_up(k, 0, 1) raises w0 to 80. The change moved the loads of gate 0 group 1, gate 1 and down (schedule.py lines 42 to 45) into the section of ffn.run and down.product, lines 39 and 40. Section.finish orders later sections, and Tile adds no wait between the instructions of one body. load.py lines 33 and 37 drop the marks, and the products are emitted before the marks exist. hold(started) delays just S, so the PE reads while the transfer is unproved. Up, gate 1 and down have the same gap.

~~~diff
--- a/src/falcon3/down.py
+++ b/src/falcon3/down.py
@@ -6,7 +6,7 @@
         b = k.bank[i % 4]
         k.P.wait(p.bank_free[i % 4])
         for j in range(8):
-            k.P.wait(p.hid_in[j])
+            k.P.wait(p.hid_in[j], p.down_in[j])
             mm = k.pe.matmul(b[:, 0:256], p.down[:, j, pairs(i)], p.hid[:, j, :], start=j == 0, stop=j == 7)
         full = k.P.up(mm)
         line, copy = (k.V, k.dve.tensor_copy) if i % 2 else (k.A, k.act.copy)
--- a/src/falcon3/ffn.py
+++ b/src/falcon3/ffn.py
@@ -13,6 +13,7 @@
     for i, w in enumerate((p.gate[m // 4], p.up[m // 4])):
         out = k.bank[m][:, 256 * i + 128 * t:256 * i + 128 * t + 128]
         for j in (*range(8 * group, 8 * group + 8, 2), *range(8 * group + 1, 8 * group + 8, 2)):
+            k.P.wait(p.gate_in[m // 4, group][2 * i + j % 2])
             mm = k.pe.matmul(out, w[:, j, 128 * (m % 4):128 * (m % 4) + 128], p.x1_all[t][:, j // 2, 128 * (j % 2):128 * (j % 2) + 128],
                              start=i == 0 and j == 0 and t == 0, stop=j == 15, skip_group_check=True)
     return mm
@@ -31,7 +32,7 @@
     k.V.wait(th_in)
     k.V.wait(k.V.up(k.dve.scalar_tensor_tensor(th[:], th[:], 1.0, g[:, 0, :], ALU.add, ALU.mult)))
     return k.V.up(k.dve.scalar_tensor_tensor(p.hid[:, m, :], th[:], 0.5, g[:, 1, :], ALU.mult, ALU.mult))
-def tiles(k, h, rows):
+def first_group(k, h, rows):
     p = k.f
     for t in range(2):
         for m in range(4 * h, 4 * h + 4):
@@ -40,6 +41,8 @@
                 p.started = k.P.up(mm)
         if h == 0:
             rows.append(factors(k, t))
+def tiles(k, h, rows):
+    p = k.f
     for m in range(4 * h, 4 * h + 4):
         gate_up(k, m, 0, 1)
         full = k.P.up(gate_up(k, m, 1, 1))
@@ -49,11 +52,15 @@
         if m:
             p.hid_in.append(close(k, m - 1, p.ths[m - 1]))
     return full
+def begin(k):
+    k.f.rows = []
+    first_group(k, 0, k.f.rows)
 def run(k):
     p = k.f
-    p.hid_in, p.ths, p.bank_free, rows = [], [], {}, []
+    p.hid_in, p.ths, p.bank_free, rows = [], [], {}, p.rows
     p.half_done = tiles(k, 0, rows)
     k.P.wait(*rows)
+    first_group(k, 1, rows)
     tiles(k, 1, rows)
     p.hid_in.append(close(k, 7, p.ths[7]))
     k.section.uses(*p.gate, *p.up, *p.x1_all, p.ssq_all, p.small, p.rbc, p.diag2, *p.glu, *p.th, p.hid, *k.bank, k.c.ones_f, k.c.ident_f, k.c.eps)
--- a/src/falcon3/load.py
+++ b/src/falcon3/load.py
@@ -26,13 +26,13 @@
         paired(k, k.f.wo, "falcon3_w_o", 4 * h, 4 * h + 4)
 def gate_up(k, h, group):
     p, c = k.f, slice(4 * group, 4 * group + 4)
+    marks = p.gate_in[h, group] = []
     for tensor, name in ((p.gate[h], "falcon3_w_gate"), (p.up[h], "falcon3_w_up")):
         src = k.ins[name].rearrange("(c p m) n -> p c m n", p=128, m=2)
         dst = tensor[:].rearrange("p (c m) n -> p c m n", m=2)
         for m in range(2):
-            k.w.load(tensor, dst[:, c, m, :], src[:, c, m, 512 * h:512 * h + 512])
+            marks.append(k.w.load(tensor, dst[:, c, m, :], src[:, c, m, 512 * h:512 * h + 512]))
 def down(k):
     src = k.ins["falcon3_w_down"].rearrange("(k p) n -> p k n", p=128)
-    for j in range(8):
-        k.w.load(k.f.down, k.f.down[:, j, :], src[:, j, :])
+    k.f.down_in = [k.w.load(k.f.down, k.f.down[:, j, :], src[:, j, :]) for j in range(8)]
 
--- a/src/falcon3/plan.py
+++ b/src/falcon3/plan.py
@@ -8,7 +8,7 @@
         self.xT = A.take("f_xT", [128, 16, 256], BF16, EARLY)
         self.wq, self.wk, self.wv = (A.take(f"f_w{n}", [128, 16, 256], BF16, EARLY) for n in "qkv")
         self.wo = A.take("f_wo", [128, 16, 256], BF16, (F_FRONT, F_WO2))
-        self.gate, self.up = [], []
+        self.gate, self.up, self.gate_in = [], [], {}
         for h, last in ((0, F_FFN), (1, F_FFN2)):
             B = a.region(f"B{h}")
             self.gate.append(B.take(f"f_gate{h}", [128, 16, 512], BF16, (F_FRONT, last)))
--- a/src/schedule.py
+++ b/src/schedule.py
@@ -36,13 +36,14 @@
     wo.send_squares(k)
     wo.send_residual(k)
     with Section(k):
-        ffn.run(k)
-        down.product(k, range(6))
+        ffn.begin(k)
         k.w.hold(k.f.started)
         load.gate_up(k, 0, 1)
         load.gate_up(k, 1, 0)
         load.gate_up(k, 1, 1)
         load.down(k)
+        ffn.run(k)
+        down.product(k, range(6))
         m_load.first(k)
         m_load.second(k)
         k.w.hold(k.f.half_done)
~~~

The kernel likely passes: the PE waits for each gate, up and down piece before it reads it, S keeps the order of its queue, and S waits on a PE count that needs no later load, so no cycle arises. The outputs likely match the reference.

~~~text
tile_stack_falcon3_mt5d_qwen306.py: 40 modules, 1525 lines
Relative error of output 0 in the simulator: 4.504e-03
Relative error of output 1 in the simulator: 7.213e-03
Relative error of output 2 in the simulator: 7.249e-03
1 passed
~~~

## Why

The change put the loads of the second group of gate 0 and up 0, and of gate 1, up 1 and down, into the section in which ffn.py and down.py first read them. src/falcon3/load.py dropped their marks, no PE wait covered them there, and per 02-tile.md Tile puts no wait between instructions of one tile_critical body. The check reported a RaceCondition: a matmul read f_gate0 having waited on w0 >= 64, while the SP transfer raises w0 to 80. With these loads emitted before their readers and PE waits on their marks, the kernel passed; one patch covered all, so the runs do not isolate up, gate 1 or down. For these weights, loads in an earlier section or PE waits on marks within the reading section held, while unwaited same-section loads failed.

Read before the verdict: src/schedule.py:1-80, src/common/lines.py:1-42, src/falcon3/ffn.py:1-64, src/falcon3/plan.py:1-53, src/falcon3/down.py:1-23, src/common/stream.py:1-16, docs/trainium-docs/programming-models/02-tile.md:114-172.
